# Will this change to a Trainium2 kernel pass its check?

The kernel runs 3 model parts in a row (vitl, musicgen, llama1b) on the 8 cores of one Trainium2 chip. It is written with Tile and Bass and kept as a source tree under src/, which a build step joins into one file. The check builds it, runs it in the instruction-level simulator with the race detector on, and compares the outputs with a reference. The source before the change passes.

## The change

~~~diff
--- a/src/common/arena.py
+++ b/src/common/arena.py
@@ -2,7 +2,7 @@
 KB = 1024
 WEIGHTS = 112 * KB
 CONSTS = WEIGHTS
-STATE = CONSTS + 7 * KB
+STATE = CONSTS + 8 * KB
 END = 206 * KB
 BANKS = 8
 class Arena:
--- a/src/common/attend.py
+++ b/src/common/attend.py
@@ -59,8 +59,8 @@
     nc.tensor.wait_ge(s.dve, n.dve + 8)
     for b in range(NT):
         fold(1, b)
-    for h in range(2):
-        weigh(h).then_inc(s.pe, 1)
+    weigh(0)
+    weigh(1).then_inc(s.pe, 1)
     def maxima(h, i):
         w = 128 * (i + 1) if causal else T
         nc.vector.wait_ge(s.pe, n.pe + 3 * h + i + 1)
@@ -75,11 +75,7 @@
     maxima(1, 1)
     maxima(1, 2)
     topT_out(1)
-    for h in range(2):
-        H = slice(64 * h, 64 * h + 64)
-        nc.vector.wait_ge(s.pe, n.pe + 16 + h)
-        nc.vector.reciprocal(sb["rec"][H, :], k.ps[H, 6, :T]).then_inc(s.dve, 1)
-    nc.vector.wait_ge(s.dve, n.dve + 10)
+    nc.vector.wait_ge(s.act, n.act + 9)
     nc.vector.tensor_tensor(by_token(sb["mixT"][:]), natural(k.ps[:, 5, :T]), natural(sb["rec"][:]), ALU.mult).then_inc(s.dve, 1)
     nc.scalar.wait_ge(s.pe, n.pe + 7)
     nc.scalar.copy(v[:], narrow(k, 7)[:, 0:T].rearrange("p (i e) -> p i e", i=NT)).then_inc(s.act, 1)
@@ -87,5 +83,9 @@
         for b in range(NT):
             nc.scalar.wait_ge(s.pe, n.pe + 9 + 4 * h + b)
             nc.scalar.activation(p[:, h, b, lo(b) :], k.ps[:, KEYED[h][b], lo(b) : T], ACT.Exp, scale=SCALE).then_inc(s.act, 1)
-    return n._replace(pe=n.pe + 17, act=n.act + 7, dve=n.dve + 11)
+    nc.scalar.wait_ge(s.pe, n.pe + 16)
+    nc.scalar.activation(sb["rec"][:], k.ps[:, 6, :T], ACT.Ln).then_inc(s.act, 1)
+    nc.scalar.wait_ge(s.act, n.act + 8)
+    nc.scalar.activation(sb["rec"][:], sb["rec"][:], ACT.Exp, scale=-1.0).then_inc(s.act, 1)
+    return n._replace(pe=n.pe + 16, act=n.act + 9, dve=n.dve + 9)
 
--- a/src/common/consts.py
+++ b/src/common/consts.py
@@ -5,7 +5,7 @@
 TABLE, _END = arena.stack(arena.CONSTS, [
     ("ident", [128, 128], BF), ("mask_qk", [128, 128], BF), ("mask_kq", [128, 128], BF), ("ones", [128, 64], BF),
     ("picks", [128, NT, 64], BF), ("half2", [2, 2, 64], BF), ("sel8", [8, 4, 2, 64], BF), ("minus3", [3, 3, 128], BF),
-    ("minus8", [8, 8, 128], BF), ("pick16", [128, 32], BF), ("odd", [128, 2, 32], BF), ("neghalf", [128, 1], FP)])
+    ("minus8", [8, 8, 128], BF), ("pick16", [128, 32], BF), ("odd", [128, 2, 32], BF), ("neghalf", [128, 1], FP), ("zeros", [128, 512], BF)])
 assert _END <= arena.STATE
 def diagonal(nc, t, pattern, value):
     nc.gpsimd.affine_select(t, t, pattern, ALU.not_equal, value, base=0, channel_multiplier=1)
@@ -26,13 +26,14 @@
         t = g.affine_select(c[name][:], c[name][:], [[-q, 128]], ALU.is_ge, NEG, base=0, channel_multiplier=q)
     t.then_inc(s.gp, 1)
     v = nc.vector
+    v.memset(c["zeros"][:], 0.0).then_inc(s.dve, 1)
     v.memset(c["ones"][:], 1.0)
     for name in ("mixall0", "mixall1"):
         v.memset(c[name][:, 384:], 0.0)
     for name in ("picks", "pick16", "odd", "own"):
         t = v.memset(c[name][:], 0.0)
     t.then_inc(s.dve, 1)
-    v.wait_ge(s.dve, n.dve + 1)
+    v.wait_ge(s.dve, n.dve + 2)
     v.wait_ge(s.gp, n.gp + 2)
     with nc.allow_low_precision("sums of one 1 and zeros"):
         for i in range(NT):
@@ -42,5 +43,5 @@
         src = c["ident"][:, 64 * h : 64 * h + 32].rearrange("p (i j o) -> p i j o", i=2, o=2)[:, :, :, 1]
         t = v.tensor_copy(c["odd"][:, h, :16].rearrange("p (i j) -> p i j", j=8), src)
     t.then_inc(s.dve, 1)
-    return n._replace(gp=n.gp + 3, dve=n.dve + 2)
+    return n._replace(gp=n.gp + 3, dve=n.dve + 3)
 
--- a/src/common/mlp.py
+++ b/src/common/mlp.py
@@ -1,10 +1,11 @@
-from src.common import exchange
+from src.common import exchange, warm
 from src.common.norm_rows import PIECE_TILES
 from src.common.sems import AG_SLOTS, RING, RS_SLOTS
 from src.common.shapes import D, HALF, NT, T, by_token, natural
 DOWN = (7, 1, 2, 3, 4, 5)
 def up(k, n, w, first, parts, piece, leave):
     nc, sb, s = k.nc, k.sb, k.s
+    warm.idle(k, 14)
     nc.tensor.wait_ge(s.dve, n.dve)
     for a in range(2):
         slot = (piece + a) % AG_SLOTS
@@ -45,6 +46,8 @@
         if piece + i >= RS_SLOTS:
             nc.gpsimd.wait_ge(s.rs_free, 16 * ((piece + i) // RS_SLOTS))
         exchange.scatter(k, sb[f"rs{slot}"][:], sb["part"][:, i, :], s.rs[slot], "R (S j) c -> S (R j) c")
+    nc.tensor.wait_ge(s.dve, n.dve + 1)
+    warm.idle(k, 12)
     return n._replace(pe=n.pe + 6, act=n.act + 3, dve=n.dve + 3, tx=n.tx + 3)
 def collect(k, n, piece, tell):
     nc, sb, s = k.nc, k.sb, k.s
--- a/src/common/norm_rows.py
+++ b/src/common/norm_rows.py
@@ -1,30 +1,35 @@
+from src.common import warm
 from src.common.shapes import ALU, HALF, OWN
 PIECE_TILES = ((0, 1, 4, 5), (2, 3, 6, 7))
-def run(k, n, src, ready, eps, gain, shift, mine):
+def run(k, n, src, ready, eps, gain, shift, mine, vectors=()):
     nc, sb, s = k.nc, k.sb, k.s
     st, mv, hg, scale = (sb[c] for c in ("stats", "mv", "hg", "scale"))
     up, low = slice(64, 128), slice(0, 64)
     v = nc.vector
-    for sem, value in ready:
-        v.wait_ge(sem, value)
+    v.wait_ge(*ready)
+    if vectors:
+        v.wait_ge(*vectors)
+        nc.tensor.wait_ge(*vectors)
     v.bn_stats(st[:, 0:6], src).then_inc(s.dve, 1)
     v.wait_ge(s.dve, n.dve + 1)
     v.tensor_copy(st[low, 6:12], st[up, 0:6]).then_inc(s.dve, 1)
     v.wait_ge(s.dve, n.dve + 2)
     v.bn_aggr(mv[low, 0:2], st[low, :]).then_inc(s.dve, 1)
     v.wait_ge(s.dve, n.dve + 3)
-    v.tensor_scalar(mv[low, 2:3], mv[low, 1:2], eps, None, ALU.add)
     v.tensor_copy(mv[up, 0:1], mv[low, 0:1]).then_inc(s.dve, 1)
     v.wait_ge(s.dve, n.dve + 4)
     v.scalar_tensor_tensor(hg[:], src, mv[:, 0:1], gain, ALU.subtract, ALU.mult).then_inc(s.dve, 1)
-    v.wait_ge(s.gp, n.gp + 1)
+    v.wait_ge(s.gp, n.gp + 2)
     v.tensor_copy(mv[up, 3:4], mv[low, 3:4]).then_inc(s.dve, 1)
     v.wait_ge(s.dve, n.dve + 6)
     v.tensor_scalar(scale[:], sb["ident"][:], mv[:, 3:4], None, ALU.mult).then_inc(s.dve, 1)
-    nc.gpsimd.wait_ge(s.dve, n.dve + 4)
+    nc.gpsimd.wait_ge(s.dve, n.dve + 3)
+    nc.gpsimd.tensor_scalar(mv[low, 2:3], mv[low, 1:2], eps, None, ALU.add).then_inc(s.gp, 1)
+    nc.gpsimd.wait_ge(s.gp, n.gp + 1)
     nc.gpsimd.tensor_tensor(mv[low, 3:4], mv[low, 2:3], sb["neghalf"][low, :], ALU.pow).then_inc(s.gp, 1)
     for a in range(2):
         nc.tensor.matmul(k.ps[:, 1 + a, 0:256], lhsT=shift, rhs=sb["sel8"][:, 2 * a : 2 * a + 2, :, :].rearrange("q k n l -> q (k n l)"), start=True, stop=False)
+    warm.idle(k, 9)
     nc.tensor.wait_ge(s.dve, n.dve + 7)
     for a in range(2):
         for b in range(2):
@@ -38,7 +43,7 @@
     nc.scalar.copy(*out(0)).then_inc(s.act, 1)
     v.wait_ge(s.pe, n.pe + 2)
     v.tensor_copy(*out(1)).then_inc(s.dve, 1)
-    return n._replace(pe=n.pe + 2, act=n.act + 1, dve=n.dve + 8, gp=n.gp + 1)
+    return n._replace(pe=n.pe + 2, act=n.act + 1, dve=n.dve + 8, gp=n.gp + 2)
 def keep(k, n, src):
     nc, sb, s = k.nc, k.sb, k.s
     nc.scalar.copy(sb["hi"][:], src).then_inc(s.act, 1)
--- a/src/common/stream.py
+++ b/src/common/stream.py
@@ -4,6 +4,9 @@
     n: int
     dst: Any
     src: Any
+def check(loads):
+    assert [x.n for x in loads] == list(range(len(loads)))
+    return loads
 def issue(k, loads, after=()):
     for sem, value in after:
         k.nc.sync.wait_ge(sem, value)
--- /dev/null
+++ b/src/common/warm.py
@@ -0,0 +1,6 @@
+BANK = 7
+def idle(k, products, bank=BANK):
+    z = k.sb["zeros"]
+    for _ in range(products):
+        k.nc.tensor.matmul(k.ps[:, bank, :], lhsT=z[:, 0:128], rhs=z[:], start=True, stop=True)
+
--- a/src/llama1b/gate_up.py
+++ b/src/llama1b/gate_up.py
@@ -6,8 +6,7 @@
     for half, (engine, sem) in enumerate(((nc.vector, s.dve), (nc.gpsimd, s.gp))):
         engine.wait_ge(s.lh, 16)
         g = sb["gcol"][:, 8 * half : 8 * half + 8].unsqueeze(1).unsqueeze(3).broadcast_to([128, CORES, KT, 16])
-        if half:
-            engine.wait_ge(s.dve, n.dve)
+        engine.wait_ge(s.dve, n.dve)
         engine.tensor_tensor(sb[f"lh{half}"][:], sb["lhall"][:], g, ALU.mult).then_inc(sem, 1)
     slots = lambda t: t.rearrange("p r (i j) -> p i r j", i=2)
     for m in range(8):
--- a/src/llama1b/norm.py
+++ b/src/llama1b/norm.py
@@ -1,4 +1,4 @@
-from src.common import exchange
+from src.common import exchange, warm
 from src.common.shapes import ALU
 from src.llama1b import config as cfg
 def gain(k, n):
@@ -30,6 +30,7 @@
     v.tensor_copy(mv[up, 3:4], mv[low, 3:4]).then_inc(s.dve, 1)
     v.wait_ge(s.dve, n.dve + 6)
     v.tensor_scalar(sb["scale"][:, 0:32].rearrange("p (h t) -> p h t", h=2), sb["odd"][:, :, :16], mv[:, 3:4], None, ALU.mult).then_inc(s.dve, 1)
+    warm.idle(k, 10)
     nc.tensor.wait_ge(s.dve, n.dve + 7)
     for q in range(4):
         t = nc.tensor.matmul(k.ps[:, 1, 32 * q : 32 * q + 32], lhsT=y1[:, 128 * q : 128 * q + 128], rhs=sb["scale"][:, 0:32], start=True, stop=True)
--- a/src/llama1b/plan.py
+++ b/src/llama1b/plan.py
@@ -12,8 +12,9 @@
 assert BACK_END <= plan.TABLE["rec"][2]
 GAIN, END = arena.stack(plan.LAYERS + 21 * KB, [("gv", [16, 128], BF), ("gcol", [128, 16], FP)])
 TABLE = WEIGHTS | FRONT | BACK | GAIN
-def loads(k, name, at, src):
-    return parts(at, k.sb[name][:], tiles(k.io[src]), 4)
+def loads(k):
+    rows = ((cfg.GATE, "l_wgate", "gate"), (cfg.UP, "l_wup", "up"), (cfg.DOWN, "l_wdn", "down"))
+    return [x for at, name, c in rows for x in parts(at, k.sb[name][:], tiles(k.io["llama1b_w_" + c]), 4)]
 def vectors(k):
     return [(k.sb["gv"][:], k.io["llama1b_g_m"].rearrange("(k p) -> k p", p=128))]
 
--- a/src/musicgen/attention.py
+++ b/src/musicgen/attention.py
@@ -1,9 +1,10 @@
-from src.common import attend, exchange, qkv
+from src.common import attend, exchange, qkv, warm
 from src.common.gather import arrivals, tile
 from src.common.norm_rows import PIECE_TILES
 from src.musicgen import config as cfg
 def run(k, n):
     s, sb = k.s, k.sb
+    warm.idle(k, 14)
     n = qkv.run(k, n, ("m_wq", "m_wk", "m_wv"), cfg.WQ, lambda kk: tile(k, cfg.GATHER_IN, kk), PIECE_TILES[0] + PIECE_TILES[1], arrivals(k, cfg.GATHER_IN))
     n = attend.run(k, n, causal=True)
     k.nc.gpsimd.wait_ge(s.dve, n.dve)
--- a/src/musicgen/cross.py
+++ b/src/musicgen/cross.py
@@ -58,10 +58,12 @@
                 nc.tensor.matmul(k.ps[H, 3, 48 * r : 48 * r + 48], lhsT=kv[:, r, 1, H], rhs=cp[:, r, h, :], start=True, stop=True)
             t = nc.tensor.matmul(k.ps[H, 4, 192 * b : 192 * b + 192].rearrange("p (r l) -> p r l", r=4), lhsT=sb["ones"][:], rhs=cp[:, 4 * b : 4 * b + 4, h, :], start=True, stop=True)
     t.then_inc(s.pe, 1)
-    nc.vector.wait_ge(s.pe, n.pe + 6)
-    flat = lambda t: t[:].rearrange("p r l -> p (r l)")
-    nc.vector.reciprocal(flat(sb["crec"]), k.ps[:, 4, 0:384]).then_inc(s.dve, 1)
-    nc.vector.wait_ge(s.dve, n.dve + 4)
-    nc.vector.tensor_tensor(sb["cmix"][:, 0:384], k.ps[:, 3, 0:384], flat(sb["crec"]), ALU.mult).then_inc(s.dve, 1)
-    return n._replace(pe=n.pe + 6, act=n.act + 2, dve=n.dve + 5)
+    flat = sb["crec"][:].rearrange("p r l -> p (r l)")
+    nc.scalar.wait_ge(s.pe, n.pe + 6)
+    nc.scalar.activation(flat, k.ps[:, 4, 0:384], ACT.Ln).then_inc(s.act, 1)
+    nc.scalar.wait_ge(s.act, n.act + 3)
+    nc.scalar.activation(flat, flat, ACT.Exp, scale=-1.0).then_inc(s.act, 1)
+    nc.vector.wait_ge(s.act, n.act + 4)
+    nc.vector.tensor_tensor(sb["cmix"][:, 0:384], k.ps[:, 3, 0:384], flat, ALU.mult).then_inc(s.dve, 1)
+    return n._replace(pe=n.pe + 6, act=n.act + 4, dve=n.dve + 4)
 
--- a/src/musicgen/mlp.py
+++ b/src/musicgen/mlp.py
@@ -3,9 +3,12 @@
 from src.musicgen import config as cfg
 def run(k, n):
     nc, s, sb = k.nc, k.s, k.sb
+    nc.scalar.preload_act_table(ACT.Gelu_apprx_tanh)
     def leave(m):
         nc.scalar.wait_ge(s.pe, n.pe + m + 1)
         nc.scalar.activation(sb["hid"][:, m, :], k.ps[:, 3 + m, :T], ACT.Gelu_apprx_tanh).then_inc(s.act, 1)
     n = mlp.up(k, n, "m_wup", cfg.WUP, 2, cfg.GATHER_MLP, leave)._replace(act=n.act + 4)
-    return mlp.down(k, n, "m_wdn", cfg.WDN, 2, cfg.REDUCE, (s.act, n.act), piece_in=cfg.GATHER_MLP, tell=False)
+    n = mlp.down(k, n, "m_wdn", cfg.WDN, 2, cfg.REDUCE, (s.act, n.act), piece_in=cfg.GATHER_MLP, tell=False)
+    nc.scalar.preload_act_table(ACT.Silu)
+    return n
 
--- a/src/musicgen/norm_in.py
+++ b/src/musicgen/norm_in.py
@@ -3,6 +3,7 @@
 from src.musicgen import config as cfg
 def run(k, n):
     s, sb = k.s, k.sb
-    n = norm_rows.run(k, n, sb["y0"][:], [(s.act, n.act), (s.vec[cfg.VEC], 16 * 9)], cfg.EPS, sb["gain1"][:], sb["shift1"][:], sb["mine1"])
+    n = norm_rows.run(k, n, sb["y0"][:], (s.act, n.act), cfg.EPS, sb["gain1"][:], sb["shift1"][:], sb["mine1"],
+                      vectors=(s.vec[cfg.VEC], 16 * 9))
     return send(k, n, "mine1", cfg.GATHER_IN)
 
--- a/src/musicgen/plan.py
+++ b/src/musicgen/plan.py
@@ -20,16 +20,11 @@
     sb, io = k.sb, k.io
     return [Load(cfg.MEM, sb["mem"][:], io["musicgen_mem"]),
             Load(cfg.WCK, sb["m_wck"][:], tiles(io["musicgen_w_ck"])), Load(cfg.WCV, sb["m_wcv"][:], tiles(io["musicgen_w_cv"]))]
-def loads_attention(k):
+def loads(k):
     sb, io = k.sb, k.io
+    two = lambda at, c: parts(at, sb["m_w" + c][:], tiles(io["musicgen_w_" + {"up": "up", "dn": "down"}.get(c, c)]), 2)
     out = [Load(cfg.WQ + j, sb["m_w" + c][:], tiles(io["musicgen_w_" + c])) for j, c in enumerate("qkv")]
-    return out + parts(cfg.WO, sb["m_wo"][:], tiles(io["musicgen_w_o"]), 2)
-def loads_cross(k):
-    sb, io = k.sb, k.io
-    return [x for at, c in ((cfg.WCQ, "cq"), (cfg.WCO, "co")) for x in parts(at, sb["m_w" + c][:], tiles(io["musicgen_w_" + c]), 2)]
-def loads_mlp(k):
-    sb, io = k.sb, k.io
-    return parts(cfg.WUP, sb["m_wup"][:], tiles(io["musicgen_w_up"]), 2) + parts(cfg.WDN, sb["m_wdn"][:], tiles(io["musicgen_w_down"]), 2)
+    return out + two(cfg.WO, "o") + two(cfg.WCQ, "cq") + two(cfg.WCO, "co") + two(cfg.WUP, "up") + two(cfg.WDN, "dn")
 def vectors(k):
     io, sb, out = k.io, k.sb, []
     for i, c in enumerate("acm"):
--- a/src/musicgen/project.py
+++ b/src/musicgen/project.py
@@ -6,7 +6,7 @@
     nc.tensor.wait_ge(s.mix[1], 16)
     n = rows.project(k, n, "mixall1", "m_wo", cfg.WO, 2)
     src = k.ps[:, rows.BANK, :]
-    n = norm_rows.run(k, n, src, [(s.pe, n.pe)], cfg.EPS, sb["gain2"][:], sb["shift2"][:], sb["mine0"])
+    n = norm_rows.run(k, n, src, (s.pe, n.pe), cfg.EPS, sb["gain2"][:], sb["shift2"][:], sb["mine0"])
     nc.scalar.wait_ge(s.dve, n.dve - 3)
     return norm_rows.keep(k, n, src)
 
--- a/src/musicgen/project_cross.py
+++ b/src/musicgen/project_cross.py
@@ -7,7 +7,7 @@
     nc.tensor.wait_ge(s.dve, n.dve)
     n = rows.project(k, n, "cmix", "m_wco", cfg.WCO, 2)
     src = k.ps[:, rows.BANK, :]
-    n = norm_rows.run(k, n, src, [(s.pe, n.pe)], cfg.EPS, sb["gain3"][:], sb["shift3"][:], sb["mine1"])
+    n = norm_rows.run(k, n, src, (s.pe, n.pe), cfg.EPS, sb["gain3"][:], sb["shift3"][:], sb["mine1"])
     n = send(k, n, "mine1", cfg.GATHER_MLP)
     nc.scalar.wait_ge(s.dve, n.dve - 3)
     return norm_rows.keep(k, n, src)
--- a/src/schedule.py
+++ b/src/schedule.py
@@ -1,68 +1,78 @@
 from concourse import bass
-from src.common import consts, exchange, outputs, stream
+from src.common import consts, exchange, outputs, stream, warm
 from src.common.section import close, section
 from src.common.shapes import HALF, J, NT
 from src.llama1b import config as l_cfg, down as l_down, gate_up as l_gate_up, norm as l_norm, plan as l_plan
 from src.musicgen import attention as m_attention, config as m_cfg, cross as m_cross, mlp as m_mlp, norm_in as m_norm
 from src.musicgen import out as m_out, plan as m_plan, project as m_project, project_cross as m_project_cross, source as m_source
 from src.vitl import attention as v_attention, config as v_cfg, mlp as v_mlp, norm_in as v_norm, out as v_out, plan as v_plan, project as v_project
+EXP_LN = "natural_log_exp_and_others"
 def own_rows(k):
     pid = k.nc.scalar.partition_id()
     x, own = k.io["vitl_x"], k.sb["own"]
     return [(own[64 * h + J * i : 64 * h + J * i + J, :], x[bass.ds(pid * J + 128 * i, J), HALF * h : HALF * h + HALF]) for i in range(NT) for h in range(2)]
-def vitl(k, n):
+def loads(k):
+    return stream.check(v_plan.loads_front(k) + m_plan.loads_source(k) + v_plan.loads_mlp(k) + m_plan.loads(k) + l_plan.loads(k))
+def vitl(k, n, w):
     nc, s = k.nc, k.s
     with section(k, "vitl", s.done[0]):
-        stream.issue(k, v_plan.loads_in(k))
+        nc.scalar.preload_act_table_set(EXP_LN)
+        stream.issue(k, w[0:8])
         stream.vectors(k, nc.scalar, v_cfg.VEC_IN, v_plan.vectors_in(k))
         n = consts.build(k, n)
-        nc.scalar.wait_ge(s.dve, 1)
+        nc.scalar.wait_ge(s.dve, 2)
         stream.vectors(k, nc.scalar, v_cfg.VEC_OWN, own_rows(k))
         stream.vectors(k, nc.scalar, v_cfg.VEC_MID, v_plan.vectors_mid(k))
+        nc.tensor.wait_ge(s.dve, 1)
+        warm.idle(k, 24)
         n = v_norm.run(k, n)
         nc.gpsimd.wait_ge(s.pe, n.pe)
         exchange.tell(k, s.entered, release=[k.sb["x"][:], k.sb["xn"][:]])
         n = n._replace(tx=1)
-        stream.issue(k, m_plan.loads_source(k), after=[(s.pe, n.pe)])
-        stream.issue(k, v_plan.loads_mlp(k))
+        stream.issue(k, w[8:15], after=[(s.pe, n.pe)])
+        n = v_attention.run(k, n)
+        n = m_source.run(k, n)
+        warm.idle(k, 8)
+        stream.issue(k, w[15:19], after=[(s.mix[0], 16)])
         stream.vectors(k, nc.sync, m_cfg.VEC, m_plan.vectors(k))
-        n = v_attention.run(k, n)
-        stream.issue(k, m_plan.loads_attention(k))
-        n = m_source.run(k, n)
         n = v_project.run(k, n)
-        stream.issue(k, m_plan.loads_cross(k))
+        stream.issue(k, w[19:21], after=[(s.ag[1], 16)])
         n = v_mlp.run(k, n)
-        stream.issue(k, m_plan.loads_mlp(k))
+        stream.issue(k, w[21:22], after=[(s.rs[2], 16)])
         n = v_out.run(k, n)
         close(k, n)
     return n
-def musicgen(k, n):
+def musicgen(k, n, w):
     nc, s = k.nc, k.s
     with section(k, "musicgen", s.done[1], [(s.stored[0], "y0all")]):
         n = m_norm.run(k, n)
         n = outputs.send(k, n, "y0", "y0all", s.rows[0])
-        stream.issue(k, l_plan.loads(k, "l_wgate", l_cfg.GATE, "llama1b_w_gate"))
+        stream.issue(k, w[22:28], after=[(s.ag[3], 16)])
         n = m_attention.run(k, n)
+        warm.idle(k, 10)
         nc.gpsimd.wait_ge(s.rows[0], 96)
         nc.gpsimd.nop().then_inc(s.stored[0], 1)
+        stream.issue(k, w[28:33], after=[(s.mix[1], 16)])
         n = m_project.run(k, n)
         n = m_cross.queries(k, n)
-        stream.issue(k, l_plan.loads(k, "l_wup", l_cfg.UP, "llama1b_w_up"), after=[(s.pe, n.pe)])
         n = m_cross.run(k, n)
         n = m_project_cross.run(k, n)
-        stream.issue(k, l_plan.loads(k, "l_wdn", l_cfg.DOWN, "llama1b_w_down"), after=[(s.pe, n.pe)])
+        stream.issue(k, w[33:35], after=[(s.ag[1], 32)])
+        n = m_mlp.run(k, n)
+        stream.issue(k, w[35:36], after=[(s.rs[1], 32)])
         stream.vectors(k, nc.sync, l_cfg.VEC, l_plan.vectors(k))
-        n = m_mlp.run(k, n)
         n = m_out.run(k, n)
         close(k, n)
     return n
-def llama1b(k, n):
+def llama1b(k, n, w):
     nc, s = k.nc, k.s
     chunks = range(l_cfg.CHUNKS)
     with section(k, "llama1b", s.done[2], [(s.stored[1], "y1all")] + [(s.stored[2 + c], f"y2_{c}") for c in chunks]):
+        n = l_norm.run(k, n)
         n = l_norm.gain(k, n)
-        n = l_norm.run(k, n._replace(act=n.act))
         n = outputs.send(k, n, "y1", "y1all", s.rows[1])
+        stream.issue(k, w[36:40], after=[(s.lh, 16)])
+        warm.idle(k, 12)
         n = l_gate_up.run(k, n)
         nc.gpsimd.wait_ge(s.rows[1], 96)
         nc.gpsimd.nop().then_inc(s.stored[1], 1)
@@ -74,10 +84,11 @@
     return n
 def run(k, n, outs):
     store = lambda out, name: k.nc.sync.dma_start(out=out.rearrange("(i p) c -> p i c", p=128), in_=k.sb[name][:])
-    n = vitl(k, n)
-    n = musicgen(k, n)
+    w = loads(k)
+    n = vitl(k, n, w)
+    n = musicgen(k, n, w)
     store(outs[0], "y0all")
-    n = llama1b(k, n)
+    n = llama1b(k, n, w)
     store(outs[1], "y1all")
     for c in range(l_cfg.CHUNKS):
         k.nc.sync.dma_start(out=outs[2][:, HALF * c : HALF * c + HALF], in_=k.sb[f"y2_{c}"][: l_cfg.OUT, :])
--- a/src/vitl/mlp.py
+++ b/src/vitl/mlp.py
@@ -4,6 +4,7 @@
 def run(k, n):
     nc, s, sb = k.nc, k.s, k.sb
     sig, hid, vcol = sb["sig"], sb["hid"], sb["vcol"]
+    nc.scalar.preload_act_table(ACT.Sigmoid)
     def leave(m):
         bank = k.ps[:, 3 + m, :T]
         nc.scalar.wait_ge(s.pe, n.pe + m + 1)
@@ -13,5 +14,7 @@
         nc.vector.wait_ge(s.act, n.act + m + 1)
         nc.vector.scalar_tensor_tensor(hid[:, m, :], bank, vcol[:, 19 + m : 20 + m], sig[:, m % 2, :], ALU.add, ALU.mult).then_inc(s.dve, 1)
     n = mlp.up(k, n, "v_wup", cfg.WUP, 2, 0, leave)._replace(act=n.act + 4, dve=n.dve + 4)
-    return mlp.down(k, n, "v_wdn", cfg.WDN, 2, 0, (s.dve, n.dve), piece_in=0, tell=True)
+    n = mlp.down(k, n, "v_wdn", cfg.WDN, 2, 0, (s.dve, n.dve), piece_in=0, tell=True)
+    nc.scalar.preload_act_table_set("natural_log_exp_and_others")
+    return n
 
--- a/src/vitl/plan.py
+++ b/src/vitl/plan.py
@@ -15,7 +15,7 @@
     ("v_bo", [2, HALF], BF), ("v_bdn", [2, HALF], BF)])
 TABLE = WEIGHTS | OTHERS | {
     "x": ([128, NT, D], BF, X_AT), "xn": ([128, NT, D], BF, XN_AT), "hT": ([128, KT, T], BF, HT_AT)}
-def loads_in(k):
+def loads_front(k):
     sb, io = k.sb, k.io
     out = [Load(cfg.X + i, sb["x"][:, i, :], io["vitl_x"][128 * i : 128 * i + 128, :]) for i in range(NT)]
     out += [Load(cfg.WQ + j, sb["v_w" + c][:], tiles(io["vitl_w_" + c])) for j, c in enumerate("qkv")]
--- a/src/vitl/project.py
+++ b/src/vitl/project.py
@@ -9,7 +9,7 @@
     nc.tensor.wait_ge(s.mix[0], 16)
     n = rows.project(k, n, "mixall0", "v_wo", cfg.WO, 2)
     src = k.ps[:, rows.BANK, :]
-    n = norm_rows.run(k, n, src, [(s.pe, n.pe)], cfg.EPS, sb["gain0"][:], sb["shift0"][:], sb["mine0"])
+    n = norm_rows.run(k, n, src, (s.pe, n.pe), cfg.EPS, sb["gain0"][:], sb["shift0"][:], sb["mine0"])
     n = send(k, n, "mine0", 0)
     nc.scalar.wait_ge(s.dve, n.dve - 3)
     return norm_rows.keep(k, n, src)
~~~

## Review

The diff splits the wait list of norm_rows.run into ready and vectors, and moves the musicgen vector loads, on the sync queue before and after, behind w[15:19]. Which lines of src/ touch the vec semaphores, the gain and shift tiles, and stream.vectors?

~~~text
$ grep -rnE 's\.vec|vectors|"?(gain|shift)[0-9i]|norm_rows\.run|VEC' src
src/main.py:8:COLS, ROWS, VEC = (None, ALL), (ALL, None), (ALL,)
src/main.py:11:    spec |= {f"vitl_b_{n}": VEC for n in ("q", "k", "v", "up")} | {"vitl_w_down": ROWS}
src/vitl/config.py:3:VEC_IN, VEC_OWN, VEC_MID = 0, 1, 2
src/vitl/norm_in.py:31:    nc.tensor.wait_ge(s.vec[cfg.VEC_IN], 16 * 6)
src/vitl/project.py:6:    nc.tensor.wait_ge(s.vec[cfg.VEC_OWN], 16 * 6)
src/vitl/project.py:7:    nc.tensor.wait_ge(s.vec[cfg.VEC_MID], 16 * 5)
src/vitl/project.py:12:    n = norm_rows.run(k, n, src, [(s.pe, n.pe)], cfg.EPS, sb["gain0"][:], sb["shift0"][:], sb["mine0"])
src/vitl/plan.py:26:def vectors_in(k):
src/vitl/plan.py:31:def vectors_mid(k):
src/vitl/plan.py:34:    out = [(sb["gain0"][64 * n : 64 * n + 64, :], gain[n : n + 1, :].broadcast_to([64, HALF])) for n in range(2)]
src/vitl/plan.py:35:    out.append((sb["shift0"][:], io["vitl_b_m"].rearrange("(k p) -> k p", p=128)))
src/musicgen/config.py:5:VEC = 3
src/musicgen/norm_in.py:6:    n = norm_rows.run(k, n, sb["y0"][:], [(s.act, n.act), (s.vec[cfg.VEC], 16 * 9)], cfg.EPS, sb["gain1"][:], sb["shift1"][:], sb["mine1"])
src/musicgen/project.py:9:    n = norm_rows.run(k, n, src, [(s.pe, n.pe)], cfg.EPS, sb["gain2"][:], sb["shift2"][:], sb["mine0"])
src/musicgen/plan.py:33:def vectors(k):
src/musicgen/project_cross.py:10:    n = norm_rows.run(k, n, src, [(s.pe, n.pe)], cfg.EPS, sb["gain3"][:], sb["shift3"][:], sb["mine1"])
src/schedule.py:17:        stream.vectors(k, nc.scalar, v_cfg.VEC_IN, v_plan.vectors_in(k))
src/schedule.py:20:        stream.vectors(k, nc.scalar, v_cfg.VEC_OWN, own_rows(k))
src/schedule.py:21:        stream.vectors(k, nc.scalar, v_cfg.VEC_MID, v_plan.vectors_mid(k))
src/schedule.py:28:        stream.vectors(k, nc.sync, m_cfg.VEC, m_plan.vectors(k))
src/schedule.py:54:        stream.vectors(k, nc.sync, l_cfg.VEC, l_plan.vectors(k))
src/common/stream.py:14:def vectors(k, engine, batch, pairs):
src/common/stream.py:16:        engine.dma_start(out=dst, in_=src).then_inc(k.s.vec[batch], 16)
src/llama1b/norm.py:6:    nc.tensor.wait_ge(s.vec[cfg.VEC], 16)
src/llama1b/config.py:3:VEC = 4
src/llama1b/plan.py:17:def vectors(k):
~~~

The grep listed norm_in's vec wait of 16 * 9 passed to norm_rows.run, and the musicgen and llama1b vector loads on the sync queue. How does norm_rows.run use src, mv, gain, shift and the banks, and which waits stand before each engine's first access?

~~~text
$ cat -n src/common/norm_rows.py | sed -n '1,55p'
1	from src.common.shapes import ALU, HALF, OWN
2	PIECE_TILES = ((0, 1, 4, 5), (2, 3, 6, 7))
3	def run(k, n, src, ready, eps, gain, shift, mine):
4	    nc, sb, s = k.nc, k.sb, k.s
5	    st, mv, hg, scale = (sb[c] for c in ("stats", "mv", "hg", "scale"))
6	    up, low = slice(64, 128), slice(0, 64)
7	    v = nc.vector
8	    for sem, value in ready:
9	        v.wait_ge(sem, value)
10	    v.bn_stats(st[:, 0:6], src).then_inc(s.dve, 1)
11	    v.wait_ge(s.dve, n.dve + 1)
12	    v.tensor_copy(st[low, 6:12], st[up, 0:6]).then_inc(s.dve, 1)
13	    v.wait_ge(s.dve, n.dve + 2)
14	    v.bn_aggr(mv[low, 0:2], st[low, :]).then_inc(s.dve, 1)
15	    v.wait_ge(s.dve, n.dve + 3)
16	    v.tensor_scalar(mv[low, 2:3], mv[low, 1:2], eps, None, ALU.add)
17	    v.tensor_copy(mv[up, 0:1], mv[low, 0:1]).then_inc(s.dve, 1)
18	    v.wait_ge(s.dve, n.dve + 4)
19	    v.scalar_tensor_tensor(hg[:], src, mv[:, 0:1], gain, ALU.subtract, ALU.mult).then_inc(s.dve, 1)
20	    v.wait_ge(s.gp, n.gp + 1)
21	    v.tensor_copy(mv[up, 3:4], mv[low, 3:4]).then_inc(s.dve, 1)
22	    v.wait_ge(s.dve, n.dve + 6)
23	    v.tensor_scalar(scale[:], sb["ident"][:], mv[:, 3:4], None, ALU.mult).then_inc(s.dve, 1)
24	    nc.gpsimd.wait_ge(s.dve, n.dve + 4)
25	    nc.gpsimd.tensor_tensor(mv[low, 3:4], mv[low, 2:3], sb["neghalf"][low, :], ALU.pow).then_inc(s.gp, 1)
26	    for a in range(2):
27	        nc.tensor.matmul(k.ps[:, 1 + a, 0:256], lhsT=shift, rhs=sb["sel8"][:, 2 * a : 2 * a + 2, :, :].rearrange("q k n l -> q (k n l)"), start=True, stop=False)
28	    nc.tensor.wait_ge(s.dve, n.dve + 7)
29	    for a in range(2):
30	        for b in range(2):
31	            at = 128 * (2 * a + b)
32	            t = nc.tensor.matmul(k.ps[:, 1 + a, 128 * b : 128 * b + 128], lhsT=hg[:, at : at + 128], rhs=scale[:], start=False, stop=b == 1)
33	        t.then_inc(s.pe, 1)
34	    def out(a):
35	        return (mine[:, 4 * a : 4 * a + 4, :].rearrange("p (n b) l -> p b n l", n=2),
36	                k.ps[:, 1 + a, 0:256].rearrange("p (b n l) -> p b n l", b=2, n=2)[:, :, :, :OWN])
37	    nc.scalar.wait_ge(s.pe, n.pe + 1)
38	    nc.scalar.copy(*out(0)).then_inc(s.act, 1)
39	    v.wait_ge(s.pe, n.pe + 2)
40	    v.tensor_copy(*out(1)).then_inc(s.dve, 1)
41	    return n._replace(pe=n.pe + 2, act=n.act + 1, dve=n.dve + 8, gp=n.gp + 1)
42	def keep(k, n, src):
43	    nc, sb, s = k.nc, k.sb, k.s
44	    nc.scalar.copy(sb["hi"][:], src).then_inc(s.act, 1)
45	    nc.vector.wait_ge(s.act, n.act + 1)
46	    nc.vector.tensor_tensor(sb["lo"][:], src, sb["hi"][:], ALU.subtract).then_inc(s.dve, 1)
47	    return n._replace(act=n.act + 1, dve=n.dve + 1)
~~~

Lines 8-28 show that only vector waits for the vectors; line 27 reads shift on tensor, so the new tensor wait adds order. warm.idle writes bank 7 and issue gates weight loads by new counts. Which bank does rows.BANK name, and where do the load numbers, addresses and slots stand?

~~~text
$ grep -rnE 'BANK\b|KEYED|narrow|Load\(|KB\b|arena\.stack|_SLOTS|^RING|s\.weights|s\.w\[|ldw|^[A-Z_, ]+ = [0-9]' src
src/vitl/config.py:1:EPS = 1e-5
src/vitl/config.py:2:X, WQ, WO, WUP, WDN = 0, 3, 6, 11, 13
src/vitl/config.py:3:VEC_IN, VEC_OWN, VEC_MID = 0, 1, 2
src/vitl/config.py:4:SIGMOID = 1.702
src/vitl/norm_in.py:1:from src.common.shapes import ACT, ALU, KT, NT, narrow
src/vitl/norm_in.py:6:    return narrow(k, bank)[:, at : at + 384]
src/vitl/norm_in.py:26:            nc.vector.tensor_copy(vcol[:, 0:23], narrow(k, 4)[:, 0:23]).then_inc(s.dve, 1)
src/vitl/norm_in.py:32:    nc.tensor.transpose(narrow(k, 4)[:, 0:23], sb["vp"][:], ident[:23, :23]).then_inc(s.pe, 1)
src/vitl/project.py:11:    src = k.ps[:, rows.BANK, :]
src/vitl/plan.py:2:from src.common.arena import BF, FP, KB
src/vitl/plan.py:8:    "v_wq": ([128, KT, 128], BF, 0), "v_wk": ([128, KT, 128], BF, 2 * KB), "v_wv": ([128, KT, 128], BF, 4 * KB),
src/vitl/plan.py:9:    "v_wo": ([128, KT, D], BF, 6 * KB), "v_wup": ([128, KT, 512], BF, 22 * KB), "v_wdn": ([128, 4, D], BF, 30 * KB),
src/vitl/plan.py:11:X_AT, XN_AT, HT_AT = LAYERS, LAYERS + 6 * KB, LAYERS + 12 * KB
src/vitl/plan.py:12:OTHERS, END = arena.stack(LAYERS + 18 * KB, [
src/vitl/plan.py:20:    out = [Load(cfg.X + i, sb["x"][:, i, :], io["vitl_x"][128 * i : 128 * i + 128, :]) for i in range(NT)]
src/vitl/plan.py:21:    out += [Load(cfg.WQ + j, sb["v_w" + c][:], tiles(io["vitl_w_" + c])) for j, c in enumerate("qkv")]
src/vitl/out.py:7:    nc.scalar.copy(sb["y0"][:], k.ps[:, rows.BANK, :]).then_inc(s.act, 1)
src/musicgen/cross.py:3:from src.common.shapes import ACT, ALU, AX, CORES, KT, OWN, narrow
src/musicgen/cross.py:42:    nc.tensor.transpose(narrow(k, 7)[0:8, 0:128], sb["ctop"][:], sb["ident"][:]).then_inc(s.pe, 1)
src/musicgen/cross.py:44:    nc.vector.tensor_copy(sb["ctopT"][:].rearrange("r h l -> r (h l)"), narrow(k, 7)[0:8, 0:128]).then_inc(s.dve, 1)
src/musicgen/config.py:1:EPS = 1e-5
src/musicgen/config.py:2:MK = 6
src/musicgen/config.py:3:MEM, WCK, WCV = 8, 9, 10
src/musicgen/config.py:4:WQ, WO, WCQ, WCO, WUP, WDN = 15, 18, 20, 22, 24, 26
src/musicgen/config.py:5:VEC = 3
src/musicgen/config.py:6:GATHER_IN, GATHER_MLP, REDUCE = 2, 4, 3
src/musicgen/source.py:3:from src.common.shapes import narrow
src/musicgen/source.py:10:        t = nc.tensor.transpose(narrow(k, 3)[:, 128 * m : 128 * m + 128], sb["mem"][:, 128 * m : 128 * m + 128], sb["ident"][:])
src/musicgen/source.py:13:    nc.scalar.copy(sb["memT"][:].rearrange("p m t -> p (m t)"), narrow(k, 3)[:, : 128 * cfg.MK]).then_inc(s.act, 1)
src/musicgen/project.py:8:    src = k.ps[:, rows.BANK, :]
src/musicgen/plan.py:2:from src.common.arena import BF, KB
src/musicgen/plan.py:8:    "m_wck": ([128, cfg.MK, 128], BF, 38 * KB), "m_wcv": ([128, cfg.MK, 128], BF, 38 * KB + 1536),
src/musicgen/plan.py:9:    "m_wq": ([128, KT, 128], BF, 41 * KB), "m_wk": ([128, KT, 128], BF, 43 * KB), "m_wv": ([128, KT, 128], BF, 45 * KB),
src/musicgen/plan.py:10:    "m_wo": ([128, KT, D], BF, 47 * KB), "m_wcq": ([128, KT, D], BF, 63 * KB), "m_wco": ([128, KT, D], BF, 79 * KB),
src/musicgen/plan.py:11:    "m_wup": ([128, KT, 512], BF, 96 * KB), "m_wdn": ([128, 4, D], BF, 104 * KB),
src/musicgen/plan.py:13:OTHERS, END = arena.stack(LAYERS, [
src/musicgen/plan.py:21:    return [Load(cfg.MEM, sb["mem"][:], io["musicgen_mem"]),
src/musicgen/plan.py:22:            Load(cfg.WCK, sb["m_wck"][:], tiles(io["musicgen_w_ck"])), Load(cfg.WCV, sb["m_wcv"][:], tiles(io["musicgen_w_cv"]))]
src/musicgen/plan.py:25:    out = [Load(cfg.WQ + j, sb["m_w" + c][:], tiles(io["musicgen_w_" + c])) for j, c in enumerate("qkv")]
src/musicgen/project_cross.py:9:    src = k.ps[:, rows.BANK, :]
(108 lines in all)
~~~

The grep places vitl weights from 0 to 38 KB and musicgen weights from 38 KB on, so those two do not share bytes; rows.BANK's value is not among the lines shown. How does stream.issue number its semaphores, and does a load wait for its own slot as well as for the after list?

~~~text
$ cat -n src/common/stream.py | sed -n '1,30p'
1	from typing import Any, NamedTuple
2	from src.common.sems import RING
3	class Load(NamedTuple):
4	    n: int
5	    dst: Any
6	    src: Any
7	def issue(k, loads, after=()):
8	    for sem, value in after:
9	        k.nc.sync.wait_ge(sem, value)
10	    for n, dst, src in loads:
11	        if n >= RING:
12	            k.nc.sync.wait_ge(k.s.load[n % RING], 16 * (n // RING))
13	        k.nc.sync.dma_start(out=dst, in_=src).then_inc(k.s.load[n % RING], 16)
14	def vectors(k, engine, batch, pairs):
15	    for dst, src in pairs:
16	        engine.dma_start(out=dst, in_=src).then_inc(k.s.vec[batch], 16)
17	def tiles(w):
18	    return w.rearrange("(k p) m -> p k m", p=128)
19	def parts(first, dst, src, count):
20	    step = dst.shape[1] // count
21	    return [Load(first + a, dst[:, step * a : step * a + step, :], src[:, step * a : step * a + step, :]) for a in range(count)]
~~~

Numbers 22 to 27 and 28 to 39 in the diff's w slices fall in the weights of musicgen and llama1b. In src/common, where are rows.BANK, RING, the slot counts and the wait on loaded weights set?

~~~text
$ grep -rnE 'BANK\b|KEYED =|KB\b|_SLOTS|RING|sems?\b.*=|\.ring|s\.(done|stored|lh\b|mix|entered)|ps\[' src/common
src/common/section.py:11:        listed[(done, 5)] = [k.sb[t][:] for t in sorted(k.sb.used - {t for _, t in stored})] + [k.ps[:]]
src/common/arena.py:2:KB = 1024
src/common/arena.py:3:WEIGHTS = 112 * KB
src/common/arena.py:5:STATE = CONSTS + 7 * KB
src/common/arena.py:6:END = 206 * KB
src/common/norm_rows.py:27:        nc.tensor.matmul(k.ps[:, 1 + a, 0:256], lhsT=shift, rhs=sb["sel8"][:, 2 * a : 2 * a + 2, :, :].rearrange("q k n l -> q (k n l)"), start=True, stop=False)
src/common/norm_rows.py:32:            t = nc.tensor.matmul(k.ps[:, 1 + a, 128 * b : 128 * b + 128], lhsT=hg[:, at : at + 128], rhs=scale[:], start=False, stop=b == 1)
src/common/norm_rows.py:36:                k.ps[:, 1 + a, 0:256].rearrange("p (b n l) -> p b n l", b=2, n=2)[:, :, :, :OWN])
src/common/stream.py:2:from src.common.sems import RING
src/common/stream.py:11:        if n >= RING:
src/common/stream.py:12:            k.nc.sync.wait_ge(k.s.load[n % RING], 16 * (n // RING))
src/common/stream.py:13:        k.nc.sync.dma_start(out=dst, in_=src).then_inc(k.s.load[n % RING], 16)
src/common/mlp.py:3:from src.common.sems import AG_SLOTS, RING, RS_SLOTS
src/common/mlp.py:10:        slot = (piece + a) % AG_SLOTS
src/common/mlp.py:11:        nc.tensor.wait_ge(s.ag[slot], 16 * ((piece + a) // AG_SLOTS + 1))
src/common/mlp.py:14:                nc.tensor.wait_ge(s.load[load % RING], 16 * (load // RING + 1))
src/common/mlp.py:17:                t = nc.tensor.matmul(natural(k.ps[:, 3 + m, :T]), lhsT=sb[w][:, kk, 128 * m : 128 * m + 128],
src/common/mlp.py:27:        nc.tensor.wait_ge(s.load[load % RING], 16 * (load // RING + 1))
src/common/mlp.py:31:        exchange.tell(k, s.ag_free, release=[sb[f"ag{piece_in % AG_SLOTS}"][:], sb[f"ag{(piece_in + 1) % AG_SLOTS}"][:]])
src/common/mlp.py:35:            bank = k.ps[:, DOWN[2 * i + h], :]
src/common/mlp.py:39:            engine, copy, sem = (nc.vector, nc.vector.tensor_copy, s.dve) if h == 0 else (nc.scalar, nc.scalar.copy, s.act)
src/common/mlp.py:44:        slot = (piece + i) % RS_SLOTS
src/common/mlp.py:45:        if piece + i >= RS_SLOTS:
src/common/mlp.py:46:            nc.gpsimd.wait_ge(s.rs_free, 16 * ((piece + i) // RS_SLOTS))
src/common/mlp.py:51:    slots = [(piece + i) % RS_SLOTS for i in range(NT)]
src/common/mlp.py:53:        nc.tensor.wait_ge(s.rs[slot], 16 * ((piece + i) // RS_SLOTS + 1))
src/common/mlp.py:55:            t = nc.tensor.matmul(k.ps[64 * h : 64 * h + 64, 0, :], lhsT=sb["picks"][:, i, :], rhs=sb[f"rs{slot}"][:, HALF * h : HALF * h + HALF], start=False, stop=i == NT - 1)
src/common/rows.py:1:from src.common.sems import RING
src/common/rows.py:3:BANK = 0
src/common/rows.py:7:        nc.tensor.matmul(k.ps[:, BANK, :], lhsT=sb["ident"][:], rhs=sb[t][:], start=a == 0, stop=False)
src/common/rows.py:9:        nc.tensor.matmul(k.ps[:, BANK, :], lhsT=sb["half2"][:].rearrange("q n l -> q (n l)"), rhs=sb[bias][:], start=False, stop=False)
src/common/rows.py:15:            nc.tensor.wait_ge(s.load[load % RING], 16 * (load // RING + 1))
src/common/rows.py:17:            t = nc.tensor.matmul(k.ps[half(h), BANK, :], lhsT=sb[src][:, OWN * kk : OWN * kk + 64],
src/common/plan.py:3:from src.common.sems import AG_SLOTS, RS_SLOTS
src/common/plan.py:14:    *((f"ag{i}", [128, CORES, 4, OWN], BF) for i in range(AG_SLOTS)),
src/common/plan.py:15:    *((f"rs{i}", [128, D], BF) for i in range(RS_SLOTS)),
src/common/exchange.py:3:    t = k.nc.gpsimd.remote_dma_broadcast_einops(dst, src, remote_sem=arrived, local_sem=k.s.sent, repeat=pattern, sizes=sizes or None)
src/common/exchange.py:6:    t = k.nc.gpsimd.remote_dma_broadcast_einops(dst, src, remote_sem=arrived, local_sem=k.s.sent, rearrange=pattern, sizes=sizes or None)
src/common/exchange.py:8:def tell(k, sem, release=()):
src/common/exchange.py:9:    t = k.nc.gpsimd.remote_sem_update_broadcast(sem, k.s.sent, release=list(release))
(70 lines in all)
~~~

The diff issues llama1b loads 28 to 35 from inside musicgen, while musicgen weights lie between 38 and 112 KB. Which bytes do l_wgate, l_wup and l_wdn take, and which musicgen weights lie under them?

~~~text
$ cat -n src/llama1b/plan.py | sed -n '1,20p'
1	from src.common import arena, plan
2	from src.common.arena import BF, FP, KB
3	from src.common.shapes import CORES, HALF, KT
4	from src.common.stream import parts, tiles
5	from src.llama1b import config as cfg
6	WEIGHTS = {
7	    "l_wgate": ([128, 16, 1024], BF, 0), "l_wup": ([128, 16, 1024], BF, 32 * KB), "l_wdn": ([128, 8, 2048], BF, 64 * KB)}
8	FRONT, FRONT_END = arena.stack(plan.LAYERS, [
9	    ("lh", [128, KT, 16], BF), ("lhall", [128, CORES, KT, 16], BF), ("lh0", [128, CORES, KT, 16], BF), ("lh1", [128, CORES, KT, 16], BF),
10	    ("sl", [128, 2, 128], BF), ("hidT", [128, 8, 128], BF), ("fin", [128, HALF], BF)])
11	BACK, BACK_END = arena.stack(plan.TABLE["q2"][2], [("lpart", [128, 2048], BF), *((f"y2_{c}", [128, HALF], BF) for c in range(cfg.CHUNKS))])
12	assert BACK_END <= plan.TABLE["rec"][2]
13	GAIN, END = arena.stack(plan.LAYERS + 21 * KB, [("gv", [16, 128], BF), ("gcol", [128, 16], FP)])
14	TABLE = WEIGHTS | FRONT | BACK | GAIN
15	def loads(k, name, at, src):
16	    return parts(at, k.sb[name][:], tiles(k.io[src]), 4)
17	def vectors(k):
18	    return [(k.sb["gv"][:], k.io["llama1b_g_m"].rearrange("(k p) -> k p", p=128))]
~~~

stream.py lines 10-13 gate each load from number RING on by its ring predecessor, rows.BANK is 0, and loads 28 to 39 fill 0 to 96 KB, over vitl weights up to 38 KB and over musicgen weights from there. The diff builds all loads before the first section, and section.py line 11 builds a list from k.sb.used. When does used fill and what does that list order?

~~~text
$ cat -n src/common/section.py | sed -n '1,40p'
1	from contextlib import contextmanager
2	@contextmanager
3	def section(k, name, done, stored=()):
4	    nc = k.nc
5	    listed = {(sem, 1): [k.sb[t][:]] for sem, t in stored}
6	    k.sb.used.clear()
7	    with k.tc.tile_critical(name=name, done=listed):
8	        yield
9	        for engine in (nc.tensor, nc.vector, nc.scalar, nc.gpsimd, nc.sync):
10	            engine.nop().then_inc(done, 1)
11	        listed[(done, 5)] = [k.sb[t][:] for t in sorted(k.sb.used - {t for _, t in stored})] + [k.ps[:]]
12	def close(k, n):
13	    s, nc = k.s, k.nc
14	    nc.tensor.wait_ge(s.pe, n.pe)
15	    nc.scalar.wait_ge(s.act, n.act)
16	    nc.vector.wait_ge(s.dve, n.dve)
17	    nc.gpsimd.wait_ge(s.gp, n.gp)
18	    nc.gpsimd.wait_ge(s.sent, 16 * n.tx)
~~~

section.py clears used on entry and lists, besides the stored tiles and k.ps, the tiles looked up inside, so loads built earlier leave m_wq, m_wk, m_wv, m_wo and m_wcq off vitl's list unless looked up there. How do lib/concourse and its checks treat a tile that a critical touches but done does not list?

~~~text
$ grep -rnE 'tile_critical|critical.*(done|listed)|done.*critical|not in done|_critical_done|done:.*dict' lib/concourse
(library or docs, not printed)
~~~

The grep pointed to tile_rust.pyi line 849 for tile_critical and line 854 for its done argument. What do those stub lines say of tensors left out of done: a refusal, or a plain lack of ordering that the kernel's own semaphores must supply?

~~~text
$ cat -n lib/concourse/tile_rust.pyi | sed -n '849,925p'
(library or docs, not printed)
~~~

The stub at lines 849 to 855 gives the signature and says nothing of unlisted tensors, so that hazard stays open for m_wq to m_wcq. Do the pages under docs/ state what done must list, and what follows when a tensor is missing?

~~~text
$ grep -rnE 'done=|\bdone\b.*(list|tensor|AP)|(every|each|all) tensor.*(critical|section)' docs
(library or docs, not printed)
~~~

The docs grep pointed to 02-tile.md lines 147 to 160; line 160 speaks of a left-out tensor: the drains stay, with a warning, when the context writes it or alloc_sbuf_tensor_at placed it, and the line goes on about accesses. What do those lines say of access to a left-out tensor, and of drains?

~~~text
$ cat -n docs/trainium-docs/programming-models/02-tile.md | sed -n '147,162p'
(library or docs, not printed)
~~~

02-tile.md line 160 answers this: where done omits a tensor that the section writes, or one put at its address by alloc_sbuf_tensor_at, the drains stay, with a warning, and an access to such a tensor waits for all earlier work, so lost order is unlikely there. Open: bank 7 after m_source.run, and gain moved behind llama1b's norm. Which banks do source and gain write and read, and what are AG_SLOTS and RS_SLOTS?

~~~text
$ grep -rnE 'memT|m_wck|gcol|"gv"|^(AG_SLOTS|RS_SLOTS|RING)|KEYED =|ps\[[^,]*, (1|[4-9]),|ps\[:, [a-z]|narrow\(k, ([4-9]|[a-z])|s\.lh\b' src
src/vitl/norm_in.py:6:    return narrow(k, bank)[:, at : at + 384]
src/vitl/norm_in.py:26:            nc.vector.tensor_copy(vcol[:, 0:23], narrow(k, 4)[:, 0:23]).then_inc(s.dve, 1)
src/vitl/norm_in.py:32:    nc.tensor.transpose(narrow(k, 4)[:, 0:23], sb["vp"][:], ident[:23, :23]).then_inc(s.pe, 1)
src/vitl/project.py:11:    src = k.ps[:, rows.BANK, :]
src/vitl/out.py:7:    nc.scalar.copy(sb["y0"][:], k.ps[:, rows.BANK, :]).then_inc(s.act, 1)
src/musicgen/cross.py:42:    nc.tensor.transpose(narrow(k, 7)[0:8, 0:128], sb["ctop"][:], sb["ident"][:]).then_inc(s.pe, 1)
src/musicgen/cross.py:44:    nc.vector.tensor_copy(sb["ctopT"][:].rearrange("r h l -> r (h l)"), narrow(k, 7)[0:8, 0:128]).then_inc(s.dve, 1)
src/musicgen/cross.py:59:            t = nc.tensor.matmul(k.ps[H, 4, 192 * b : 192 * b + 192].rearrange("p (r l) -> p r l", r=4), lhsT=sb["ones"][:], rhs=cp[:, 4 * b : 4 * b + 4, h, :], start=True, stop=True)
src/musicgen/cross.py:63:    nc.vector.reciprocal(flat(sb["crec"]), k.ps[:, 4, 0:384]).then_inc(s.dve, 1)
src/musicgen/source.py:13:    nc.scalar.copy(sb["memT"][:].rearrange("p m t -> p (m t)"), narrow(k, 3)[:, : 128 * cfg.MK]).then_inc(s.act, 1)
src/musicgen/source.py:17:            src, w = sb["memT"][:, m, :], sb["m_wcv" if part else "m_wck"][:, m, :]
src/musicgen/source.py:18:            t = nc.tensor.matmul(k.ps[:, 4, 128 * part : 128 * part + 128], lhsT=src if part else w, rhs=w if part else src, start=m == 0, stop=m == cfg.MK - 1)
src/musicgen/source.py:21:    nc.vector.tensor_copy(sb["kvmine"][:], k.ps[:, 4, 0:256].rearrange("p (a m) -> p a m", a=2)).then_inc(s.dve, 1)
src/musicgen/project.py:8:    src = k.ps[:, rows.BANK, :]
src/musicgen/plan.py:8:    "m_wck": ([128, cfg.MK, 128], BF, 38 * KB), "m_wcv": ([128, cfg.MK, 128], BF, 38 * KB + 1536),
src/musicgen/plan.py:14:    ("mem", [128, 128 * cfg.MK], BF), ("memT", [128, cfg.MK, 128], BF), ("kvmine", [128, 2, 128], BF),
src/musicgen/plan.py:22:            Load(cfg.WCK, sb["m_wck"][:], tiles(io["musicgen_w_ck"])), Load(cfg.WCV, sb["m_wcv"][:], tiles(io["musicgen_w_cv"]))]
src/musicgen/project_cross.py:9:    src = k.ps[:, rows.BANK, :]
src/musicgen/out.py:8:    nc.scalar.copy(sb["y1"][:], k.ps[:, rows.BANK, :]).then_inc(s.act, 1)
src/common/sems.py:2:RING = 8
src/common/sems.py:3:AG_SLOTS = 4
src/common/sems.py:4:RS_SLOTS = 4
src/common/attend.py:2:KEYED = ((6, 0, 1), (2, 3, 4))
src/common/attend.py:26:        nc.tensor.transpose(narrow(k, 7)[0:3, 512 + 128 * h : 640 + 128 * h], top[:, h, 0:3], sb["ident"][:]).then_inc(s.pe, 1)
src/common/attend.py:31:            nc.tensor.matmul(k.ps[H, 5, lo(b) : T], lhsT=v[:, b, H], rhs=p[:, h, b, lo(b) :], start=b == 0, stop=b == NT - 1)
src/common/attend.py:32:            t = nc.tensor.matmul(k.ps[H, 6, lo(b) : T], lhsT=sb["ones"][:], rhs=p[:, h, b, lo(b) :], start=b == 0, stop=b == NT - 1)
src/common/attend.py:41:        t = nc.tensor.transpose(narrow(k, 7)[:, 128 * i : 128 * i + 128], sb["vT"][:, 128 * i : 128 * i + 128], sb["ident"][:])
src/common/attend.py:70:        nc.vector.tensor_copy(topT[:, h, :], narrow(k, 7)[0:3, 512 + 128 * h : 640 + 128 * h]).then_inc(s.dve, 1)
src/common/attend.py:81:        nc.vector.reciprocal(sb["rec"][H, :], k.ps[H, 6, :T]).then_inc(s.dve, 1)
src/common/attend.py:83:    nc.vector.tensor_tensor(by_token(sb["mixT"][:]), natural(k.ps[:, 5, :T]), natural(sb["rec"][:]), ALU.mult).then_inc(s.dve, 1)
src/common/attend.py:85:    nc.scalar.copy(v[:], narrow(k, 7)[:, 0:T].rearrange("p (i e) -> p i e", i=NT)).then_inc(s.act, 1)
src/common/shapes.py:33:def narrow(k, bank):
src/common/shapes.py:34:    return k.ps[:, bank, :].bitcast(BF16)
src/common/qkv.py:26:        leave("act", sb["q2"][H, h, :], k.ps[H, 4, :T], 0, H).then_inc(s.act, 1)
src/common/qkv.py:28:    leave("dve", sb["kT"][:], k.ps[:, 5, :T], 1, slice(0, 128)).then_inc(s.dve, 1)
src/common/qkv.py:30:    leave("act", sb["vT"][:], k.ps[:, 6, :T], 2, slice(0, 128)).then_inc(s.act, 1)
src/llama1b/norm.py:7:    turned = k.ps[:, 2, :].bitcast(sb["gv"][:].dtype)[:, 0:16]
src/llama1b/norm.py:8:    nc.tensor.transpose(turned, sb["gv"][:], sb["ident"][:16, :16]).then_inc(s.pe, 1)
src/llama1b/norm.py:10:    nc.vector.tensor_copy(sb["gcol"][:], turned).then_inc(s.dve, 1)
src/llama1b/norm.py:35:        t = nc.tensor.matmul(k.ps[:, 1, 32 * q : 32 * q + 32], lhsT=y1[:, 128 * q : 128 * q + 128], rhs=sb["scale"][:, 0:32], start=True, stop=True)
(46 lines in all)
~~~

Source uses banks 3 and 4 and llama1b's gain bank 2, so idle's bank 7 meets neither; AG_SLOTS, RS_SLOTS are 4 and RING is 8. The later SBUF layout up to END, the table preloads and the precision of rec were not opened and stay open. Does the changed kernel pass the check?

## Verdict

1. The change reorders loads, fills bank 7 with idle products, replaces reciprocals by Ln and Exp, and splits norm_rows waits.
2. norm_in: formerly vector alone waited for nine vector DMAs (norm_rows.py:8-9). Line 27 reads shift on tensor and line 19 gain on vector; the new code makes both wait for 16 * 9.
3. norm_rows: gpsimd adds eps after count dve + 3 (bn_aggr), pow follows gp + 1, vector waits gp + 2. Ordered.
4. Bank 7: attend.py:26, 41, 70, 85 use it; tensor waits dve + 8 before the last fold. That v's copy precedes line 31 is likely; that wait was not read. source.py uses 3 and 4. mlp.down's wait of dve + 1 covers DOWN[0] = 7 (lines 35-39). cross.py:44 precedes project_cross's dve wait.
5. Load gates: four slots give ag[1] 16, then 32 for piece 5; ag[3] 16 for piece 3; rs[2] 16 for piece 2; rs[1] 32 for piece 5. Loads 33 to 35 cover 40 to 64 KB, the tail of m_wcv and then m_wq to the head of m_wcq, likely finished by their gates.
6. Weight tiles looked up only before the section leave done; by 02-tile.md:160, if the section writes them or alloc_sbuf_tensor_at placed them, the drains stay and an access waits for all earlier work, so lost order is unlikely.
7. Weightiest risk: step 2, closed. Open: SBUF room for 1 KB, table preloads, rec precision; each likely harmless.

Forecast: passes.

## The check

~~~text
tile_stack_vitl_musicgen_llama1b.py: 40 modules, 1150 lines
Relative error of output 0 in the simulator: 3.889e-03
Relative error of output 1 in the simulator: 6.346e-03
Relative error of output 2 in the simulator: 7.635e-03
1 passed
~~~

## What the pass rests on

The check passed with errors of 3.889e-03, 6.346e-03 and 7.635e-03. Step 2 rests on the tensor wait for the musicgen vectors before the shift matmul. In the changed norm_rows.py, which instructions does tensor issue between that wait and that matmul?

~~~text
$ cat -n src/common/norm_rows.py | sed -n '1,36p'
1	from src.common import warm
2	from src.common.shapes import ALU, HALF, OWN
3	PIECE_TILES = ((0, 1, 4, 5), (2, 3, 6, 7))
4	def run(k, n, src, ready, eps, gain, shift, mine, vectors=()):
5	    nc, sb, s = k.nc, k.sb, k.s
6	    st, mv, hg, scale = (sb[c] for c in ("stats", "mv", "hg", "scale"))
7	    up, low = slice(64, 128), slice(0, 64)
8	    v = nc.vector
9	    v.wait_ge(*ready)
10	    if vectors:
11	        v.wait_ge(*vectors)
12	        nc.tensor.wait_ge(*vectors)
13	    v.bn_stats(st[:, 0:6], src).then_inc(s.dve, 1)
14	    v.wait_ge(s.dve, n.dve + 1)
15	    v.tensor_copy(st[low, 6:12], st[up, 0:6]).then_inc(s.dve, 1)
16	    v.wait_ge(s.dve, n.dve + 2)
17	    v.bn_aggr(mv[low, 0:2], st[low, :]).then_inc(s.dve, 1)
18	    v.wait_ge(s.dve, n.dve + 3)
19	    v.tensor_copy(mv[up, 0:1], mv[low, 0:1]).then_inc(s.dve, 1)
20	    v.wait_ge(s.dve, n.dve + 4)
21	    v.scalar_tensor_tensor(hg[:], src, mv[:, 0:1], gain, ALU.subtract, ALU.mult).then_inc(s.dve, 1)
22	    v.wait_ge(s.gp, n.gp + 2)
23	    v.tensor_copy(mv[up, 3:4], mv[low, 3:4]).then_inc(s.dve, 1)
24	    v.wait_ge(s.dve, n.dve + 6)
25	    v.tensor_scalar(scale[:], sb["ident"][:], mv[:, 3:4], None, ALU.mult).then_inc(s.dve, 1)
26	    nc.gpsimd.wait_ge(s.dve, n.dve + 3)
27	    nc.gpsimd.tensor_scalar(mv[low, 2:3], mv[low, 1:2], eps, None, ALU.add).then_inc(s.gp, 1)
28	    nc.gpsimd.wait_ge(s.gp, n.gp + 1)
29	    nc.gpsimd.tensor_tensor(mv[low, 3:4], mv[low, 2:3], sb["neghalf"][low, :], ALU.pow).then_inc(s.gp, 1)
30	    for a in range(2):
31	        nc.tensor.matmul(k.ps[:, 1 + a, 0:256], lhsT=shift, rhs=sb["sel8"][:, 2 * a : 2 * a + 2, :, :].rearrange("q k n l -> q (k n l)"), start=True, stop=False)
32	    warm.idle(k, 9)
33	    nc.tensor.wait_ge(s.dve, n.dve + 7)
34	    for a in range(2):
35	        for b in range(2):
36	            at = 128 * (2 * a + b)
~~~

The tensor wait guards a read of shift1 that the vector DMAs on the sync queue write. In the changed schedule.py, which waits does sync issue after those DMAs and before the musicgen section, and does one of them order tensor by another path?

~~~text
$ cat -n src/schedule.py | sed -n '17,58p'
17	    nc, s = k.nc, k.s
18	    with section(k, "vitl", s.done[0]):
19	        nc.scalar.preload_act_table_set(EXP_LN)
20	        stream.issue(k, w[0:8])
21	        stream.vectors(k, nc.scalar, v_cfg.VEC_IN, v_plan.vectors_in(k))
22	        n = consts.build(k, n)
23	        nc.scalar.wait_ge(s.dve, 2)
24	        stream.vectors(k, nc.scalar, v_cfg.VEC_OWN, own_rows(k))
25	        stream.vectors(k, nc.scalar, v_cfg.VEC_MID, v_plan.vectors_mid(k))
26	        nc.tensor.wait_ge(s.dve, 1)
27	        warm.idle(k, 24)
28	        n = v_norm.run(k, n)
29	        nc.gpsimd.wait_ge(s.pe, n.pe)
30	        exchange.tell(k, s.entered, release=[k.sb["x"][:], k.sb["xn"][:]])
31	        n = n._replace(tx=1)
32	        stream.issue(k, w[8:15], after=[(s.pe, n.pe)])
33	        n = v_attention.run(k, n)
34	        n = m_source.run(k, n)
35	        warm.idle(k, 8)
36	        stream.issue(k, w[15:19], after=[(s.mix[0], 16)])
37	        stream.vectors(k, nc.sync, m_cfg.VEC, m_plan.vectors(k))
38	        n = v_project.run(k, n)
39	        stream.issue(k, w[19:21], after=[(s.ag[1], 16)])
40	        n = v_mlp.run(k, n)
41	        stream.issue(k, w[21:22], after=[(s.rs[2], 16)])
42	        n = v_out.run(k, n)
43	        close(k, n)
44	    return n
45	def musicgen(k, n, w):
46	    nc, s = k.nc, k.s
47	    with section(k, "musicgen", s.done[1], [(s.stored[0], "y0all")]):
48	        n = m_norm.run(k, n)
49	        n = outputs.send(k, n, "y0", "y0all", s.rows[0])
50	        stream.issue(k, w[22:28], after=[(s.ag[3], 16)])
51	        n = m_attention.run(k, n)
52	        warm.idle(k, 10)
53	        nc.gpsimd.wait_ge(s.rows[0], 96)
54	        nc.gpsimd.nop().then_inc(s.stored[0], 1)
55	        stream.issue(k, w[28:33], after=[(s.mix[1], 16)])
56	        n = m_project.run(k, n)
57	        n = m_cross.queries(k, n)
58	        n = m_cross.run(k, n)
~~~

The lines show that tensor issues the shift matmul of line 31 right behind line 12's wait, and that sync waits after line 37 of schedule.py and before the musicgen section are for ag[1], rs[2] and the ring predecessors 11 to 13 of loads 19 to 21; these predecessors were issued before the vectors. Does the kernel fail without line 12?

Line 12 of norm_rows.py makes tensor wait for all nine musicgen vector DMAs before line 31 reads shift1. The ring waits of loads 19 to 21 cover loads 11 to 13, issued at schedule.py line 32, before the vectors of line 37, so they prove nothing about those DMAs. Vector's wait of line 11 reaches tensor only at line 33, after the read. Without line 12 nothing that was read orders the DMA write of shift1 before the matmul, so the race detector should report a data race between a sync DMA and the tensor matmul.

~~~diff
--- a/src/common/norm_rows.py
+++ b/src/common/norm_rows.py
@@ -9,7 +9,6 @@
     v.wait_ge(*ready)
     if vectors:
         v.wait_ge(*vectors)
-        nc.tensor.wait_ge(*vectors)
     v.bn_stats(st[:, 0:6], src).then_inc(s.dve, 1)
     v.wait_ge(s.dve, n.dve + 1)
     v.tensor_copy(st[low, 6:12], st[up, 0:6]).then_inc(s.dve, 1)
~~~

The check likely fails with a data race on shift1: the DMA write from the sync queue against the read by the tensor matmul of norm_rows.py in the musicgen section.

~~~text
tile_stack_vitl_musicgen_llama1b.py: 40 modules, 1149 lines
E   concourse.bass_interp.WorkerRaceCondition: Worker process crashed during simulation: 1 (exit code 1), 2 (exit code 1), 4 (exit code 1), 5 (exit code 1), 6 (exit code 1), 8 (exit code 1)
E   Worker 1 raised bass_rust.RaceCondition: Single-core race (core 0)
E   READ(timed_kernel/shift1_122) without proper synchronization with prior op WRITE(timed_kernel/shift1_122) that updates vec3 to 48, but this READ only waited on vec3 >= 0. The prior op is SDMA packets on HWDGE queue of SP (qSPDynamicHW) engines 0,1,2,3,4,5,6,7 (#21 on engine 0).
E   Prior Instruction I-594 :  SP DMACopy out=[dt.bfloat16@timed_kernel/shift1_122_set:[[128, 8], [1, 128]]] in=[dt.bfloat16@musicgen_b_a_set:[[128, 8], [1, 128]]] queue=qSPDynamicHW mode=Copy oob_is_err=True cce_op=AluOpType.bypass single_packet=False ant_dge_precooked=True  update:S[vec3]+=16 layer=timed_kernel
E   Current Instruction I-862 :  PE Matmult out=[dt.float32@banks_set+512:[[4096, 128], [1, 256]]] in=[dt.bfloat16@timed_kernel/sel8_100_set:[[512, 8], [1, 256]], dt.bfloat16@timed_kernel/shift1_122_set:[[128, 8], [1, 128]]] start_tensor_calc=True stop_tensor_calc=False tile_size=(32, 128) tile_position=(0, 0)  layer=timed_kernel
E   Prior WRITE AP: PhysicalAccessPattern(ap=[[128, 8], [1, 128]], offset=0, dtype=dt.bfloat16, dynamic_ap_info=None, memref='timed_kernel/shift1_122', memsetref='timed_kernel/shift1_122_set', shape_register=None, bass_ap=None)
E   Current READ AP: PhysicalAccessPattern(ap=[[128, 8], [1, 128]], offset=0, dtype=dt.bfloat16, dynamic_ap_info=None, memref='timed_kernel/shift1_122', memsetref='timed_kernel/shift1_122_set', shape_register=None, bass_ap=None)
E   Shadow view of prior WRITE:420
E   Shadow view of current READ:420
E   Prior Instruction Traceback:
E     File "test_sim_stack_vitl_musicgen_llama1b.py", line 1161, in test_tile_stack_vitl_musicgen_llama1b
E       _rtest()
E     File "test_sim_stack_vitl_musicgen_llama1b.py", line 867, in test_tile_stack_vitl_musicgen_llama1b
E       _ret = tile_stack_vitl_musicgen_llama1b_kernel(tc, ins, outs)
E     File "src/main.py:20, in tile_stack_vitl_musicgen_llama1b_kernel
E       schedule__run(common_shapes__Kit(tc, nc, common_sems__allocate(tc), sb, arena.psum, io), common_shapes__Counts(), outs)
E     File "src/schedule.py:88, in schedule__run
E       n = schedule__vitl(k, n, w)
E     File "src/schedule.py:37, in schedule__vitl
E       common_stream__vectors(k, nc.sync, musicgen_config__VEC, musicgen_plan__vectors(k))
E     File "src/common/stream.py:19, in common_stream__vectors
E       engine.dma_start(out=dst, in_=src).then_inc(k.s.vec[batch], 16)
E   Current Instruction Traceback:
E     File "test_sim_stack_vitl_musicgen_llama1b.py", line 1161, in test_tile_stack_vitl_musicgen_llama1b
E       _rtest()
E     File "test_sim_stack_vitl_musicgen_llama1b.py", line 867, in test_tile_stack_vitl_musicgen_llama1b
E       _ret = tile_stack_vitl_musicgen_llama1b_kernel(tc, ins, outs)
E     File "src/main.py:20, in tile_stack_vitl_musicgen_llama1b_kernel
E       schedule__run(common_shapes__Kit(tc, nc, common_sems__allocate(tc), sb, arena.psum, io), common_shapes__Counts(), outs)
E     File "src/schedule.py:89, in schedule__run
E       n = schedule__musicgen(k, n, w)
E     File "src/schedule.py:48, in schedule__musicgen
E       n = musicgen_norm_in__run(k, n)
E     File "src/musicgen/norm_in.py:6, in musicgen_norm_in__run
E       n = common_norm_rows__run(k, n, sb["y0"][:], (s.act, n.act), musicgen_config__EPS, sb["gain1"][:], sb["shift1"][:], sb["mine1"],
E     File "src/common/norm_rows.py:30, in common_norm_rows__run
E       nc.tensor.matmul(k.ps[:, 1 + a, 0:256], lhsT=shift, rhs=sb["sel8"][:, 2 * a : 2 * a + 2, :, :].rearrange("q k n l -> q (k n l)"), start=True, stop=False)
E   caused by RuntimeError: in instruction I-862: OpDebugInfo(OpDebugInfoData { op_name: None, tensorizer_id: None, filename: Some("tile_stack_vitl_musicgen_llama1b.py"), lineno: Some(428), bass_funcname: Some("common_norm_rows__run"), kernel_name: Some("test_tile_stack_vitl_musicgen_llama1b:timed_kernel"), 
E   (The other workers' errors are in this exception's `raised`, and on stderr.)
1 failed
~~~

## Why

In the changed src/common/norm_rows.py, line 12 makes tensor wait for s.vec[3] to reach 16 * 9 before the matmul of line 31 reads shift1, which a DMA on the sync queue writes. With only that line removed, the run failed with a RaceCondition: the matmul had waited on vec3 >= 0, while the write of shift1 raises vec3 to 48. Vector's wait in line 11 still stood. The source before the change passed without a tensor wait there; the runs do not isolate what ordered its read, nor do they isolate the bank 7 products, the load gates or the Ln and Exp steps. In the changed schedule, the shift1 read held with tensor's own wait beside vector's and failed with vector's alone, whereas the earlier schedule passed without tensor's.

Read before the verdict: src/common/norm_rows.py:1-55, src/common/stream.py:1-30, src/llama1b/plan.py:1-20, src/common/section.py:1-40, lib/concourse/tile_rust.pyi:849-925, docs/trainium-docs/programming-models/02-tile.md:147-162.
